# Will this change to a Trainium2 kernel pass its check?

The kernel runs 3 model parts in a row (unet, rnnt, qwen05) on the 8 cores of one Trainium2 chip. It is written with Tile and Bass and kept as a source tree under src/, which a build step joins into one file. The check builds it, runs it in the instruction-level simulator with the race detector on, and compares the outputs with a reference. The source before the change passes.

## The change

~~~diff
--- a/src/common/columns.py
+++ b/src/common/columns.py
@@ -1,7 +1,4 @@
 from src.common.arena import BF16
-def load_rows(k, rows, sources):
-    for i, src in enumerate(sources):
-        k.nc.sync.dma_start(out=rows[i : i + 1, 0 : src.shape[-1]], in_=src)
 def to_columns(k, s, cols, rows, bank):
     n, width = rows.shape
     view = k.arena.banks(bank).bitcast(BF16)[0:width, 0:n]
--- a/src/common/kernel.py
+++ b/src/common/kernel.py
@@ -2,12 +2,14 @@
 from src.common import consts
 from src.common import exchange
 from src.common import order
+from src.common import stream
 class Kernel:
     def __init__(self, tc, ins, outs):
         self.tc, self.nc, self.ins, self.outs = tc, tc.nc, ins, outs
         self.arena = arena.Arena(tc)
         self.lines = order.Lines(tc)
         self.c = consts.Consts(self, 0)
+        self.stream, self.pid = stream.Stream(self), self.nc.sync.partition_id()
         self.x = exchange.Exchange(self)
     def group(self, prefix):
         return {n.removeprefix(prefix): x for n, x in self.ins.items() if n.startswith(prefix)}
--- /dev/null
+++ b/src/common/stream.py
@@ -0,0 +1,28 @@
+from typing import NamedTuple
+RING = 12
+class Load(NamedTuple):
+    tensor: object
+    out: object
+    source: object
+def whole(tensor, source):
+    return Load(tensor, tensor[:], source)
+class Stream:
+    def __init__(self, k):
+        self.tc, self.queue = k.tc, k.nc.sync
+        self.ring = [k.tc.alloc_semaphore(f"load{i}") for i in range(RING)]
+        self.gate, self.opened, self.turn = k.tc.alloc_semaphore("gate"), 0, 0
+    def open(self, inst):
+        inst.then_inc(self.gate, 1)
+        self.opened += 1
+    def send(self, loads):
+        done, counts = {}, {}
+        with self.tc.tile_critical(done=done):
+            if self.opened:
+                self.queue.wait_ge(self.gate, self.opened)
+            for load in loads:
+                sem = self.ring[self.turn % RING]
+                self.turn += 1
+                self.queue.dma_start(out=load.out, in_=load.source).then_inc(sem, 16)
+                counts[sem] = counts.get(sem, 0) + 16
+                done.setdefault((sem, counts[sem]), []).append(load.tensor[:])
+
--- a/src/qwen05/ffn.py
+++ b/src/qwen05/ffn.py
@@ -11,6 +11,8 @@
             for b, wt in enumerate((w.gate, w.up)):
                 for t in range(cf.KT):
                     mm = nc.tensor.matmul(ps[0:n, b, :], lhsT=wt[:, t, lo : lo + n], rhs=p.ht[:, t, :], start=t == 0, stop=t == cf.KT - 1)
+                    if m == b == t == 0:
+                        k.stream.open(mm)
                 s.pe.up(mm)
         for m, (lo, n) in enumerate(cf.HT):
             ps, sg = pairs[m % 4], p.sg[m % 2]
@@ -41,10 +43,6 @@
             s.pe.up(mm)
             s.dve.wait(s.pe, b + 1)
             s.dve.up(nc.vector.tensor_add(p.x[:, cols], ps[0:64, b, 0 : cf.HALF], p.x[:, cols]))
-def run(k, p, w):
-    up(k, p, w)
-    down(k, p, w)
-    fold(k, p)
 def finish(k, p):
     k.nc.vector.tensor_copy(p.h[:], p.x[:])
     k.x.gather(p.slots[:], p.h[:], "R t c -> S t R c")
--- /dev/null
+++ b/src/qwen05/layer.py
@@ -0,0 +1,15 @@
+from src.qwen05 import attention as att
+from src.qwen05 import ffn
+from src.qwen05 import norm
+def attention(k, p, w, i):
+    norm.run(k, p, 2 * i)
+    att.run(k, p, w, i)
+def up(k, p, w, i):
+    norm.run(k, p, 2 * i + 1)
+    ffn.up(k, p, w)
+def down(k, p, w):
+    ffn.down(k, p, w)
+    ffn.fold(k, p)
+def finish(k, p):
+    ffn.finish(k, p)
+
--- a/src/qwen05/load.py
+++ b/src/qwen05/load.py
@@ -1,28 +1,30 @@
 from concourse import bass
-def weights(k, w, i):
-    s, ins = k.nc.sync, k.group("qwen05_")
-    pid = s.partition_id() % 7
-    tiles = "(k p) c -> p k c"
+from src.common.stream import Load, whole
+TILES = "(k p) c -> p k c"
+def heads(k):
+    return k.pid % 7
+def attention(k, w, i):
+    ins, loads = k.group("qwen05_"), []
     for j in range(2):
-        s.dma_start(out=w.q[:, :, j * 64 : j * 64 + 64], in_=ins["w_q"][i].rearrange(tiles, p=128)[:, :, bass.ds(pid * 64 + 448 * j, 64)])
-    s.dma_start(out=w.k[:], in_=ins["w_k"][i].rearrange(tiles, p=128))
-    s.dma_start(out=w.v[:], in_=ins["w_v"][i].rearrange(tiles, p=128))
+        loads.append(Load(w.q, w.q[:, :, j * 64 : j * 64 + 64], ins["w_q"][i].rearrange(TILES, p=128)[:, :, bass.ds(heads(k) * 64 + 448 * j, 64)]))
+    loads += [whole(w.k, ins["w_k"][i].rearrange(TILES, p=128)), whole(w.v, ins["w_v"][i].rearrange(TILES, p=128))]
     for j in range(2):
-        s.dma_start(out=w.o[64 * j : 64 * j + 64, :, :], in_=ins["w_o"][i, 448 * j : 448 * j + 448, :].rearrange("(r d) c -> d r c", d=64))
-    for t, n in ((w.gate, "w_gate"), (w.up, "w_up")):
-        s.dma_start(out=t[:], in_=ins[n][i].rearrange(tiles, p=128))
-    s.dma_start(out=w.down[:, 0:4, :], in_=ins["w_down"][i, 0:512, :].rearrange("(m p) c -> p m c", p=128))
-    s.dma_start(out=w.down[0:96, 4, :], in_=ins["w_down"][i, 512:608, :])
+        loads.append(Load(w.o, w.o[64 * j : 64 * j + 64, :, :], ins["w_o"][i, 448 * j : 448 * j + 448, :].rearrange("(r d) c -> d r c", d=64)))
+    return loads
+def mlp(k, w, i):
+    ins = k.group("qwen05_")
+    loads = [whole(t, ins[n][i].rearrange(TILES, p=128)) for t, n in ((w.gate, "w_gate"), (w.up, "w_up"))]
+    loads.append(Load(w.down, w.down[:, 0:4, :], ins["w_down"][i, 0:512, :].rearrange("(m p) c -> p m c", p=128)))
+    loads.append(Load(w.down, w.down[0:96, 4, :], ins["w_down"][i, 512:608, :]))
+    return loads
 def vectors(k, p):
-    s, ins = k.nc.sync, k.group("qwen05_")
-    pid = s.partition_id() % 7
+    ins, loads = k.group("qwen05_"), []
     for i in range(2):
         for j in range(2):
-            s.dma_start(out=p.rows[2 * i : 2 * i + 1, j * 64 : j * 64 + 64], in_=ins["b_q"][i : i + 1, bass.ds(pid * 64 + 448 * j, 64)])
-        s.dma_start(out=p.rows[2 * i + 1 : 2 * i + 2, :], in_=ins["b_k"][i : i + 1, :])
-        s.dma_start(out=p.bv[:, i, :], in_=ins["b_v"][i].partition_broadcast(128))
+            loads.append(Load(p.rows, p.rows[2 * i : 2 * i + 1, j * 64 : j * 64 + 64], ins["b_q"][i : i + 1, bass.ds(heads(k) * 64 + 448 * j, 64)]))
+        loads.append(Load(p.rows, p.rows[2 * i + 1 : 2 * i + 2, :], ins["b_k"][i : i + 1, :]))
+        loads.append(Load(p.bv, p.bv[:, i, :], ins["b_v"][i].partition_broadcast(128)))
     for n, (name, i) in enumerate((("g_a", 0), ("g_m", 0), ("g_a", 1), ("g_m", 1))):
-        s.dma_start(out=p.gains[:, n, :], in_=ins[name][i].partition_broadcast(64))
-    for t, n in zip(p.angles, ("cos", "sin")):
-        s.dma_start(out=t[:], in_=ins[n][:, :].rearrange("(i p) c -> p i c", p=128))
+        loads.append(Load(p.gains, p.gains[:, n, :], ins[name][i].partition_broadcast(64)))
+    return loads + [whole(t, ins[n][:, :].rearrange("(i p) c -> p i c", p=128)) for t, n in zip(p.angles, ("cos", "sin"))]
 
--- a/src/qwen05/plan.py
+++ b/src/qwen05/plan.py
@@ -12,7 +12,7 @@
     def __init__(self, k, tables, work):
         put = Cursor(k.arena, tables)
         self.mask, self.perm = put("q_mask", [128, 128], BF16), put("q_perm", [128, 128], BF16)
-        self.perm16 = put("q_perm16", [128, 16], F32)
+        self.same = put("q_same", [128, 16], F32)
         self.fold = put("q_fold", [128, 4, 64], BF16)
         self.cos, self.sin = put("q_cos", [128, 512], BF16), put("q_sin", [128, 512], BF16)
         self.gains = put("q_gains", [64, 4, cf.C], BF16)
--- a/src/qwen05/tables.py
+++ b/src/qwen05/tables.py
@@ -4,26 +4,35 @@
 from src.common.arena import BF16
 from src.qwen05 import config as cf
 ALU = mybir.AluOpType
-def run(k, p):
-    nc, g = k.nc, k.nc.gpsimd
-    g.memset(p.mask[:], 0.0)
-    g.affine_select(out=p.mask[:], in_=p.mask[:], pattern=[[-1, 128]], compare_op=ALU.is_ge, fill=cf.MASKED, base=0, channel_multiplier=1)
-    for b in range(4):
-        g.tensor_copy(p.perm[:, b * 32 : b * 32 + 32], k.c.ident[:, (b ^ 1) * 32 : (b ^ 1) * 32 + 32])
-    g.memset(p.fold[:], 0.0)
-    same = p.perm16[:]
-    nc.vector.tensor_reduce(out=same, in_=k.c.ident32[:].rearrange("p (r s) -> p s r", s=16), axis=mybir.AxisListType.X, op=ALU.add)
-    for i in range(4):
-        g.tensor_copy(p.fold[:, i, 16 * i : 16 * i + 16], same)
-    with order.section(k, pe=[p.rows, k.c.ident, k.arena.pairs[3]], dve=[p.cols, k.arena.pairs[3]]) as s:
-        columns.to_columns(k, s, p.cols[:], p.rows[:], 7)
-    for i in (0, 2):
-        nc.vector.tensor_scalar_mul(p.cols[:, i : i + 1], p.cols[:, i : i + 1], 0.125)
-    for src, wide, out, signs in ((p.angles[0], p.angles4[0], p.cos, (1, 1)), (p.angles[1], p.angles4[1], p.sin, (-1, 1))):
+def fixed(k, p):
+    g = k.nc.gpsimd
+    with order.section(k, pool=[p.mask, p.perm, p.fold, k.c.ident, k.c.ident32, p.same]) as s:
+        s.pool.up(g.memset(p.mask[:], 0.0))
         for b in range(4):
-            nc.vector.tensor_scalar_mul(wide[:, :, b, :], src[:], float(signs[b % 2]))
-        ps = k.arena.banks(6).bitcast(BF16)
+            s.pool.up(g.tensor_copy(p.perm[:, b * 32 : b * 32 + 32], k.c.ident[:, (b ^ 1) * 32 : (b ^ 1) * 32 + 32]))
+        s.pool.up(g.memset(p.fold[:], 0.0))
+        s.pool.up(g.tensor_copy(p.same[:], k.c.ident32[:, 0:16]))
+        s.pool.own()
+        for r in range(1, 8):
+            s.pool.up(g.tensor_tensor(out=p.same[:], in0=p.same[:], in1=k.c.ident32[:, 16 * r : 16 * r + 16], op=ALU.add))
+            s.pool.own()
+        s.pool.up(g.affine_select(out=p.mask[:], in_=p.mask[:], pattern=[[-1, 128]], compare_op=ALU.is_ge, fill=cf.MASKED, base=0, channel_multiplier=1))
         for i in range(4):
-            nc.tensor.transpose(ps[:, i * 128 : i * 128 + 128], wide[:, i, :, :].rearrange("p b c -> p (b c)"), k.c.ident[:])
-        nc.vector.tensor_copy(out[:], ps[:, 0:512])
+            s.pool.up(g.tensor_copy(p.fold[:, i, 16 * i : 16 * i + 16], p.same[:]))
+def loaded(k, p):
+    nc, v, pairs = k.nc, k.nc.vector, k.arena.pairs
+    dve = [p.cols, *p.angles, *p.angles4, p.cos, p.sin, *pairs[2:]]
+    with order.section(k, pe=[p.rows, k.c.ident, *p.angles4, *pairs[2:]], dve=dve) as s:
+        s.dve.wait(s.dve, columns.to_columns(k, s, p.cols[:], p.rows[:], 7))
+        for i in (0, 2):
+            s.dve.up(v.tensor_scalar_mul(p.cols[:, i : i + 1], p.cols[:, i : i + 1], 0.125))
+        for n, (src, wide, out, signs) in enumerate(((p.angles[0], p.angles4[0], p.cos, (1, 1)), (p.angles[1], p.angles4[1], p.sin, (-1, 1)))):
+            for b in range(4):
+                count = s.dve.up(v.tensor_scalar_mul(wide[:, :, b, :], src[:], float(signs[b % 2])))
+            s.pe.wait(s.dve, count)
+            ps = k.arena.banks(5 + n).bitcast(BF16)
+            for i in range(4):
+                mm = nc.tensor.transpose(ps[:, i * 128 : i * 128 + 128], wide[:, i, :, :].rearrange("p b c -> p (b c)"), k.c.ident[:])
+            s.dve.wait(s.pe, s.pe.up(mm))
+            s.dve.up(v.tensor_copy(out[:], ps[:, 0:512]))
 
--- a/src/rnnt/layer.py
+++ b/src/rnnt/layer.py
@@ -1,12 +1,14 @@
 from src.rnnt import drive
 from src.rnnt import lstm
 from src.rnnt import mlp
-def run(k, p, y, yrows, x):
+def first(k, p, y, yrows):
     drive.first_state(k, p)
     drive.drive(k, p, y, yrows)
     lstm.run(k, p)
+def second(k, p, x):
     mlp.project(k, p)
     mlp.up(k, p)
     mlp.down(k, p, x)
+def store(k, p):
     mlp.store(k, p)
 
--- a/src/rnnt/load.py
+++ b/src/rnnt/load.py
@@ -1,14 +1,18 @@
+from src.common.stream import Load, whole
 from src.rnnt.config import VECTORS
-def run(k, p):
-    s, ins = k.nc.sync, k.group("rnnt_")
-    at = 0
+def matrix(w, source):
+    rows = source[:, :].rearrange("(k p) c -> k p c", p=128)
+    return [Load(w, w[:, t, :], rows[t]) for t in range(w.shape[1])]
+def first(k, p):
+    ins, loads, at = k.group("rnnt_"), [], 0
     for name, n in VECTORS:
-        s.dma_start(out=p.rows[at : at + n, :], in_=ins[name][:].rearrange("(m p) -> m p", p=128))
+        loads.append(Load(p.rows, p.rows[at : at + n, :], ins[name][:].rearrange("(m p) -> m p", p=128)))
         at += n
     for i, n in enumerate(("b_o", "b_mdown")):
-        s.dma_start(out=p.bias[:, i, :], in_=ins[n][:].partition_broadcast(64))
-    for t, n in zip(p.hc, ("h0", "c0")):
-        s.dma_start(out=t[:], in_=ins[n][:, :])
-    for w, n in ((p.w_in, "w_in"), (p.w_back, "w_back"), (p.w_o, "w_o"), (p.w_up, "w_mup"), (p.w_down, "w_mdown")):
-        s.dma_start(out=w[:], in_=ins[n][:, :].rearrange("(k p) c -> p k c", p=128))
+        loads.append(Load(p.bias, p.bias[:, i, :], ins[n][:].partition_broadcast(64)))
+    loads += [whole(t, ins[n][:, :]) for t, n in zip(p.hc, ("h0", "c0"))]
+    return loads + matrix(p.w_in, ins["w_in"])
+def second(k, p):
+    ins = k.group("rnnt_")
+    return [x for w, n in ((p.w_back, "w_back"), (p.w_o, "w_o"), (p.w_up, "w_mup"), (p.w_down, "w_mdown")) for x in matrix(w, ins[n])]
 
--- a/src/rnnt/lstm.py
+++ b/src/rnnt/lstm.py
@@ -4,8 +4,9 @@
 ACTF = mybir.ActivationFunctionType
 def preload(k, p, i):
     for bank, (m0, m1) in zip(cf.BANKS[i % 2], cf.GROUPS):
-        k.nc.tensor.matmul(
+        mm = k.nc.tensor.matmul(
             k.arena.banks(bank)[:, 0 : (m1 - m0) * 16], lhsT=k.c.ident32[:], rhs=p.drive[:, i, m0:m1, :].rearrange("p m s -> p (m s)"), start=True, stop=False)
+    return mm
 def recur(k, p, state, bank, m0, m1):
     ps = k.arena.banks(bank)
     for m in range(m0, m1):
@@ -17,7 +18,7 @@
     act = [p.sig, p.cand, p.out, p.sigo, p.cell, *pairs]
     dve = [p.sig, p.cand, p.out, p.sigo, p.cell, p.fc, p.ig, p.trail]
     with order.section(k, pe=[p.w_back, p.drive, p.state0, p.trail, k.c.ident32, *pairs], act=act, dve=dve) as s:
-        preload(k, p, 0)
+        k.stream.open(preload(k, p, 0))
         for i in range(cf.STEPS):
             banks = cf.BANKS[i % 2]
             state = (lambda t: p.trail[:, t, i * 16 - 16 : i * 16]) if i else (lambda t: p.state0[:, t * 16 : t * 16 + 16])
--- a/src/schedule.py
+++ b/src/schedule.py
@@ -1,36 +1,45 @@
 from src.common.kernel import Kernel
-from src.qwen05 import attention as qwen_attention
-from src.qwen05 import ffn as qwen_ffn
+from src.qwen05 import layer as qwen_layer
 from src.qwen05 import load as qwen_load
-from src.qwen05 import norm as qwen_norm
 from src.qwen05 import plan as qwen_plan
 from src.qwen05 import tables as qwen_tables
 from src.rnnt import layer as rnnt_layer
 from src.rnnt import load as rnnt_load
 from src.rnnt import plan as rnnt_plan
 from src.unet import layer as unet_layer
+from src.unet import leave as unet_leave
 from src.unet import load as unet_load
 from src.unet import plan as unet_plan
+KB = 1024
 def run(tc, ins, outs):
-    k, kb = Kernel(tc, ins, outs), 1024
-    u = unet_plan.Plan(k, 14 * kb, 111 * kb)
-    unet_load.run(k, u)
-    unet_layer.run(k, u)
-    r = rnnt_plan.Plan(k, 29 * kb, 111 * kb)
-    rnnt_load.run(k, r)
-    q = qwen_plan.Plan(k, 2 * kb, 75 * kb)
-    w = qwen_plan.Weights(k, 160 * kb, 0), qwen_plan.Weights(k, 29 * kb, 1)
-    print("ends", [e / kb for e in (k.c.end, u.weights_end, u.end, r.weights_end, r.end, q.tables_end, q.end, w[0].end, w[1].end)])
-    rnnt_layer.run(k, r, u.y, u.yrows, q.x)
-    qwen_load.vectors(k, q)
-    qwen_tables.run(k, q)
-    qwen_load.weights(k, w[0], 0)
-    for i in range(2):
-        if i:
-            qwen_load.weights(k, w[1], 1)
-        qwen_norm.run(k, q, 2 * i)
-        qwen_attention.run(k, q, w[i], i)
-        qwen_norm.run(k, q, 2 * i + 1)
-        qwen_ffn.run(k, q, w[i])
-    qwen_ffn.finish(k, q)
+    k = Kernel(tc, ins, outs)
+    u = unet_plan.Plan(k, 14 * KB, 111 * KB)
+    r = rnnt_plan.Plan(k, 29 * KB, 111 * KB)
+    q = qwen_plan.Plan(k, 2 * KB, 75 * KB)
+    w = qwen_plan.Weights(k, 160 * KB, 0), qwen_plan.Weights(k, 29 * KB, 1)
+    send = k.stream.send
+    def during(stage):
+        if stage == "conv1":
+            send(unet_load.second(k, u) + qwen_load.vectors(k, q))
+            qwen_tables.fixed(k, q)
+        elif stage == "conv2":
+            send(rnnt_load.first(k, r))
+            qwen_tables.loaded(k, q)
+        elif stage == "project":
+            send(rnnt_load.second(k, r) + qwen_load.attention(k, w[0], 0))
+    send(unet_load.first(k, u))
+    unet_layer.run(k, u, during)
+    rnnt_layer.first(k, r, u.y, u.yrows)
+    send(qwen_load.mlp(k, w[0], 0))
+    unet_leave.store(k, u)
+    rnnt_layer.second(k, r, q.x)
+    qwen_layer.attention(k, q, w[0], 0)
+    rnnt_layer.store(k, r)
+    qwen_layer.up(k, q, w[0], 0)
+    send(qwen_load.attention(k, w[1], 1) + qwen_load.mlp(k, w[1], 1))
+    qwen_layer.down(k, q, w[0])
+    qwen_layer.attention(k, q, w[1], 1)
+    qwen_layer.up(k, q, w[1], 1)
+    qwen_layer.down(k, q, w[1])
+    qwen_layer.finish(k, q)
 
--- a/src/unet/attention.py
+++ b/src/unet/attention.py
@@ -1,16 +1,21 @@
 from concourse import mybir
 from src.common import attend
+from src.common import columns
 from src.common import order
 from src.unet import config as cf
 ALU, ACTF = mybir.AluOpType, mybir.ActivationFunctionType
 def project(k, p):
     nc, pairs = k.nc, k.arena.pairs
-    pe = [p.wq, p.wk, p.wv, p.every, *pairs[:3]]
-    with order.section(k, pe=pe, act=[pairs[0], p.q, p.bq8], dve=[*pairs[1:3], p.k, p.v, p.qcols, p.bv]) as s:
+    pe = [p.qrows, k.c.ident, p.wq, p.wk, p.wv, p.every, *pairs]
+    with order.section(k, pe=pe, act=[pairs[0], p.q, p.bq8], dve=[*pairs[1:], p.k, p.v, p.qcols, p.bq8, p.bv]) as s:
+        s.dve.wait(s.dve, columns.to_columns(k, s, p.qcols[:], p.qrows[:], 7))
+        s.act.wait(s.dve, s.dve.up(nc.vector.tensor_scalar_mul(p.bq8[:], p.qcols[:, 0:1], 0.125)))
         for w, pair, line in ((p.wq, pairs[0], s.act), (p.wk, pairs[1], s.dve)):
             for t in range(cf.KT):
                 for b in range(2):
                     mm = nc.tensor.matmul(pair[:, b, 0 : cf.HALF], lhsT=w[:, t, :], rhs=p.every[:, t, b * cf.HALF : (b + 1) * cf.HALF], start=t == 0, stop=t == cf.KT - 1)
+                    if pair is pairs[0] and t == b == 0:
+                        k.stream.open(mm)
             line.wait(s.pe, s.pe.up(mm))
         two = "p (b c) -> p b c"
         s.act.up(nc.scalar.activation(out=p.q[:].rearrange(two, b=2), in_=pairs[0][:, :, 0 : cf.HALF], func=ACTF.Identity, scale=0.125, bias=p.bq8[:]))
--- a/src/unet/conv.py
+++ b/src/unet/conv.py
@@ -7,6 +7,9 @@
                 lo, hi = b * cf.HALF, b * cf.HALF + cf.HALF
                 lo, hi = (max(lo, 1), hi) if j == 0 else (lo, min(hi, cf.T - 1)) if j == 2 else (lo, hi)
                 out = pair[0:80, b, lo - b * cf.HALF : hi - b * cf.HALF]
-                mm = k.nc.tensor.matmul(out, lhsT=w[:, j, t, :], rhs=h[:, t, lo + j - 1 : hi + j - 1], start=n == 0, stop=n == 3 * cf.KT - 1)
+                mm = k.nc.tensor.matmul(
+                    out, lhsT=w[:, j, t, :], rhs=h[:, t, lo + j - 1 : hi + j - 1], start=n == 0, stop=n == 3 * cf.KT - 1)
+                if n == b == 0:
+                    k.stream.open(mm)
         s.pe.up(mm)
 
--- a/src/unet/enter.py
+++ b/src/unet/enter.py
@@ -3,8 +3,8 @@
 from src.common.arena import BF16
 def run(k, p):
     nc, v, pairs = k.nc, k.nc.vector, k.arena.pairs
-    pe = [p.xs, p.rows, p.qrows, k.c.ident, pairs[0], pairs[3]]
-    with order.section(k, pe=pe, dve=[pairs[0], pairs[3], p.x, p.cols, p.qcols, p.bq8, p.pend]) as s:
+    pe = [p.xs, p.rows, k.c.ident, pairs[0], pairs[3]]
+    with order.section(k, pe=pe, dve=[pairs[0], pairs[3], p.x, p.cols, p.pend]) as s:
         ps = k.arena.banks(0).bitcast(BF16)
         for n in range(6):
             mm = nc.tensor.transpose(ps[0:80, n * 128 : n * 128 + 128], p.xs[:, n, :], k.c.ident[:])
@@ -12,6 +12,4 @@
         s.dve.up(v.tensor_copy(p.x[:].rearrange("c (p n) -> c n p", n=6), ps[0:80, 0:768].rearrange("c (n p) -> c n p", n=6)))
         s.dve.wait(s.dve, columns.to_columns(k, s, p.cols[:], p.rows[:], 7))
         s.dve.up(v.tensor_add(p.pend[:], p.col["b_c1c"], p.col["time"]))
-        s.dve.wait(s.dve, columns.to_columns(k, s, p.qcols[:], p.qrows[:], 6))
-        s.dve.up(v.tensor_scalar_mul(p.bq8[:], p.qcols[:, 0:1], 0.125))
 
--- a/src/unet/layer.py
+++ b/src/unet/layer.py
@@ -3,16 +3,18 @@
 from src.unet import enter
 from src.unet import leave
 from src.unet import norms
-def run(k, p):
+def run(k, p, during):
     pairs = k.arena.pairs
     enter.run(k, p)
     norms.first(k, p)
     conv.run(k, p.w1, p.every, pairs[0])
+    during("conv1")
     norms.second(k, p, pairs[0])
     conv.run(k, p.w2, p.every, pairs[1])
+    during("conv2")
     norms.third(k, p, pairs[1])
     attention.project(k, p)
+    during("project")
     attention.heads(k, p)
     leave.run(k, p)
-    leave.store(k, p)
 
--- a/src/unet/load.py
+++ b/src/unet/load.py
@@ -1,17 +1,19 @@
 from concourse import bass
-from src.common import columns
+from src.common.stream import Load, whole
 from src.unet import config as cf
-def run(k, p):
-    s, ins = k.nc.sync, k.group("unet_")
-    s.dma_start(out=p.xs[:], in_=ins["x"][:, :].rearrange("(p n) c -> p n c", n=6))
-    columns.load_rows(k, p.rows, [ins[n][0:1, :] if n == "time" else ins[n][:].unsqueeze(0) for n in cf.GAINS])
-    for w, n in ((p.w1, "w_c1"), (p.w2, "w_c2")):
-        s.dma_start(out=w[:], in_=ins[n][:, :, :].rearrange("j (p k) c -> p j k c", k=5))
-    pair = (s.partition_id() % 5) * cf.PAIR
-    s.dma_start(out=p.bv[:], in_=ins["b_v"][bass.ds(pair, cf.PAIR)].partition_broadcast(128))
-    for i, n in enumerate("qk"):
-        s.dma_start(out=p.qrows[i : i + 1, :], in_=ins["b_" + n][bass.ds(pair, cf.PAIR)].unsqueeze(0))
+TILES = "(p k) c -> p k c"
+def first(k, p):
+    ins = k.group("unet_")
+    loads = [whole(p.xs, ins["x"][:, :].rearrange("(p n) c -> p n c", n=6))]
+    for i, n in enumerate(cf.GAINS):
+        loads.append(Load(p.rows, p.rows[i : i + 1, :], ins[n][0:1, :] if n == "time" else ins[n][:].unsqueeze(0)))
+    return loads + [whole(p.w1, ins["w_c1"][:, :, :].rearrange("j (p k) c -> p j k c", k=cf.KT))]
+def second(k, p):
+    ins, pair = k.group("unet_"), (k.pid % 5) * cf.PAIR
+    loads = [whole(p.w2, ins["w_c2"][:, :, :].rearrange("j (p k) c -> p j k c", k=cf.KT))]
+    loads += [Load(p.qrows, p.qrows[i : i + 1, :], ins["b_" + n][bass.ds(pair, cf.PAIR)].unsqueeze(0)) for i, n in enumerate("qk")]
+    loads.append(whole(p.bv, ins["b_v"][bass.ds(pair, cf.PAIR)].partition_broadcast(128)))
     for w, n in ((p.wq, "w_q"), (p.wk, "w_k"), (p.wv, "w_v")):
-        s.dma_start(out=w[:], in_=ins[n][:, :].rearrange("(p k) c -> p k c", k=5)[:, :, bass.ds(pair, cf.PAIR)])
-    s.dma_start(out=p.wo[:], in_=ins["w_o"][:, :].rearrange("(r p) c -> p r c", p=128))
+        loads.append(whole(w, ins[n][:, :].rearrange(TILES, k=cf.KT)[:, :, bass.ds(pair, cf.PAIR)]))
+    return loads + [whole(p.wo, ins["w_o"][:, :].rearrange("(r p) c -> p r c", p=128))]
 
~~~

## Review

The diff moves the loads of the three load.py modules into a Stream with a ring of 12 semaphores and a gate counter, and reorders the three models in src/schedule.py. Beyond the diff, nothing of src/ has been printed yet. Which files does src/ hold, and under which names?

~~~text
$ wc -l src/*
    1 src/NAME
  206 src/build.py
   29 src/common/arena.py
   62 src/common/attend.py
    9 src/common/columns.py
   26 src/common/consts.py
   15 src/common/exchange.py
   32 src/common/groupnorm.py
   13 src/common/kernel.py
   31 src/common/order.py
   10 src/common/softmax.py
    6 src/main.py
   65 src/qwen05/attention.py
   12 src/qwen05/config.py
   53 src/qwen05/ffn.py
   27 src/qwen05/load.py
   26 src/qwen05/norm.py
   44 src/qwen05/plan.py
   28 src/qwen05/tables.py
   12 src/rnnt/config.py
   31 src/rnnt/drive.py
   11 src/rnnt/layer.py
   13 src/rnnt/load.py
   44 src/rnnt/lstm.py
   63 src/rnnt/mlp.py
   30 src/rnnt/plan.py
   35 src/schedule.py
   18 src/shards.py
   43 src/unet/attention.py
   10 src/unet/config.py
   11 src/unet/conv.py
   16 src/unet/enter.py
   17 src/unet/layer.py
   29 src/unet/leave.py
   16 src/unet/load.py
   36 src/unet/norms.py
   35 src/unet/plan.py
 1165 total
~~~

The listing gave 37 files, with arena.py and order.py in src/common and a plan.py in each model folder. The change loads tensors much earlier, so bytes may be shared by two live tiles. Where is each tile placed, and by which cursor calls?

~~~text
$ grep -rnE 'put\(|Cursor|put\.|_end =|self\.end =|def put|alloc_' src
src/qwen05/plan.py:1:from src.common.arena import BF16, Cursor, F32
src/qwen05/plan.py:5:        put = Cursor(k.arena, at)
src/qwen05/plan.py:6:        self.q, self.k, self.v = (put(f"q{i}_w{n}", [128, 7, 128], BF16) for n in "qkv")
src/qwen05/plan.py:7:        self.o = put(f"q{i}_wo", [128, 7, cf.C], BF16)
src/qwen05/plan.py:8:        self.gate, self.up = put(f"q{i}_wg", [128, 7, cf.HID], BF16), put(f"q{i}_wu", [128, 7, cf.HID], BF16)
src/qwen05/plan.py:9:        self.down = put(f"q{i}_wd", [128, 5, cf.C], BF16)
src/qwen05/plan.py:10:        self.end = put.at
src/qwen05/plan.py:13:        put = Cursor(k.arena, tables)
src/qwen05/plan.py:14:        self.mask, self.perm = put("q_mask", [128, 128], BF16), put("q_perm", [128, 128], BF16)
src/qwen05/plan.py:15:        self.perm16 = put("q_perm16", [128, 16], F32)
src/qwen05/plan.py:16:        self.fold = put("q_fold", [128, 4, 64], BF16)
src/qwen05/plan.py:17:        self.cos, self.sin = put("q_cos", [128, 512], BF16), put("q_sin", [128, 512], BF16)
src/qwen05/plan.py:18:        self.gains = put("q_gains", [64, 4, cf.C], BF16)
src/qwen05/plan.py:19:        self.bv = put("q_bv", [128, 2, 128], BF16)
src/qwen05/plan.py:20:        self.rows, self.cols = put("q_rows", [4, 128], BF16), put("q_cols", [128, 4], F32)
src/qwen05/plan.py:21:        self.tables_end = put.at
src/qwen05/plan.py:22:        put = Cursor(k.arena, work)
src/qwen05/plan.py:23:        self.angles = [put(f"q_angle{i}", [128, 4, 32], BF16) for i in range(2)]
src/qwen05/plan.py:24:        self.angles4 = [put(f"q_angle4{i}", [128, 4, 4, 32], BF16) for i in range(2)]
src/qwen05/plan.py:25:        self.x, self.h = put("q_x", [64, cf.C], F32), put("q_h", [64, cf.C], BF16)
src/qwen05/plan.py:26:        self.sq, self.norm = put("q_sq", [64, cf.C], BF16), put("q_norm", [64, 8], F32)
src/qwen05/plan.py:27:        self.hrows, self.ht = put("q_hrows", [128, 4, cf.C], BF16), put("q_ht", [128, 7, 512], BF16)
src/qwen05/plan.py:28:        self.raw = [put(f"q_raw{i}", [128, 512], BF16) for i in range(2)]
src/qwen05/plan.py:29:        self.t1 = [put(f"q_t1{i}", [128, 512], BF16) for i in range(2)]
src/qwen05/plan.py:30:        self.t2 = [put(f"q_t2{i}", [128, 512], BF16) for i in range(2)]
src/qwen05/plan.py:31:        self.qk = [put(f"q_qk{i}", [128, 512], BF16) for i in range(2)]
src/qwen05/plan.py:32:        self.v = put("q_v", [128, 4, 128], BF16)
src/qwen05/plan.py:33:        self.p = [put(f"q_p{i}", [128, 512], BF16) for i in range(2)]
src/qwen05/plan.py:34:        self.pt = [put(f"q_pt{i}", [128, 512], BF16) for i in range(2)]
src/qwen05/plan.py:35:        self.soft = put("q_soft", [128, 8, 4], F32)
src/qwen05/plan.py:36:        self.mix = [put(f"q_mix{t}", [128, 128], BF16) for t in range(4)]
src/qwen05/plan.py:37:        self.mixes = put("q_mixes", [64, 8, 128], BF16)
src/qwen05/plan.py:38:        self.mixt = put("q_mixt", [128, 7, 64], BF16)
src/qwen05/plan.py:39:        self.sg = [put(f"q_sg{i}", [128, 512], F32) for i in range(2)]
src/qwen05/plan.py:40:        self.hid = put("q_hid", [128, 5, 512], BF16)
src/qwen05/plan.py:41:        self.part = [put(f"q_part{i}", [128, cf.C], BF16) for i in range(4)]
src/qwen05/plan.py:42:        self.parts = put("q_parts", [128, 4, cf.C], BF16)
src/qwen05/plan.py:43:        self.slots = put("q_slots", [64, 8, cf.C], BF16)
src/qwen05/plan.py:44:        self.end = put.at
src/common/arena.py:9:        self.slab = self.nc.alloc_sbuf_tensor("arena", [128, SIZE], mybir.dt.uint8)
(105 lines in all)
~~~

The listing gave src/common/order.py with 31 lines, and the changed sections call its up, wait and own methods. How does a section make its first and last instructions depend on other tiles, and how are counts returned?

~~~text
$ cat -n src/common/order.py | sed -n '1,31p'
1	from contextlib import contextmanager
2	class Line:
3	    def __init__(self, tc, engine, name):
4	        self.engine, self.sem, self.n = engine, tc.alloc_semaphore(name), 0
5	    def up(self, inst):
6	        inst.then_inc(self.sem, 1)
7	        self.n += 1
8	        return self.n
9	    def wait(self, other, n):
10	        if n > 0:
11	            self.engine.wait_ge(other.sem, n)
12	    def own(self):
13	        self.wait(self, self.n)
14	class Lines:
15	    def __init__(self, tc):
16	        nc = tc.nc
17	        self.pe, self.act, self.dve = Line(tc, nc.tensor, "pe"), Line(tc, nc.scalar, "act"), Line(tc, nc.vector, "dve")
18	        self.pool = Line(tc, nc.gpsimd, "pool")
19	        self.early = []
20	    def finished(self, line, n, *tensors):
21	        self.early.append((line, n, tensors))
22	@contextmanager
23	def section(k, **uses):
24	    done, lines = {}, k.lines
25	    lines.early = []
26	    for name in uses:
27	        getattr(lines, name).n = 0
28	    with k.tc.tile_critical(done=done):
29	        yield lines
30	        for line, n, tensors in [(getattr(lines, e), getattr(lines, e).n, t) for e, t in uses.items()] + lines.early:
31	            done.setdefault((line.sem, n), []).extend(t[:] for t in tensors)
~~~

order.py zeroes only the counts of the lines a section names and hands tile_critical a done map of semaphore counts to tensors; the placement print stopped at 40 of 105 lines, so rnnt and unet are still missing. How does tile_critical treat done?

~~~text
$ grep -rnE 'tile_critical|done=|done:|done\b.*sem|critical.*(clear|semaphore)|same queue|in order.*queue|queue.*in order' docs
(library or docs, not printed)
~~~

docs/trainium-docs/programming-models/02-tile.md lines 118 to 160 were pointed to: a value in done is relative to where its section begins, which lets several sections use one semaphore. What does Tile wait for when several loads of one send share a ring semaphore?

~~~text
$ cat -n docs/trainium-docs/programming-models/02-tile.md | sed -n '116,176p'
(library or docs, not printed)
~~~

02-tile.md lines 145 to 171 showed that tensors placed by alloc_sbuf_tensor_at on shared bytes under different names count as aliases, whose accesses Tile orders except between the instructions inside one body; and that, with done=, listing true values is left to the kernel. Hazards: A early loads over live unet tiles; B ring counts shared inside one send; C gate blocking the sync queue; D PSUM banks 5 to 7. Where do the unet and rnnt tiles lie?

~~~text
$ grep -rnE '^ +put = |put\((f?"[^q]|[^f"])|^(KT|KO|GAINS|VECTORS|C|T|S|PAIR|STEPS|HALF|HID|COLS|SIZE|MT)\b.*=|def (put|__call__)' src
src/qwen05/config.py:1:T = 512
src/qwen05/config.py:2:C = 896
src/qwen05/config.py:3:KT = 7
src/qwen05/config.py:6:HALF = 448
src/qwen05/config.py:9:HID = 608
src/qwen05/plan.py:5:        put = Cursor(k.arena, at)
src/qwen05/plan.py:13:        put = Cursor(k.arena, tables)
src/qwen05/plan.py:22:        put = Cursor(k.arena, work)
src/common/arena.py:5:SIZE = 206 * 1024
src/common/arena.py:25:    def __call__(self, name, shape, dtype):
src/common/consts.py:7:        self.ident32 = put("ident32", [128, 128], F32)
src/common/consts.py:8:        self.ident = put("ident", [128, 128], BF16)
src/common/consts.py:9:        self.ones32 = put("ones32", [128, 128], F32)
src/common/consts.py:10:        self.ones = put("ones", [128, 1], BF16)
src/common/consts.py:11:        self.groups = put("groups", [80, 80], F32)
src/common/consts.py:12:        self.neg_half = put("neg_half", [128, 1], F32)
src/common/consts.py:13:        self.eps = {e: put(f"eps{e}", [128, 1], F32) for e in (1e-5, 1e-6)}
src/rnnt/config.py:1:C = 640
src/rnnt/config.py:2:HALF = 320
src/rnnt/config.py:3:KT = 5
src/rnnt/config.py:5:STEPS = 4
src/rnnt/config.py:12:VECTORS = (("b_in", 20), ("b_mup", 10), ("g_m", 5), ("b_m", 5))
src/rnnt/plan.py:6:        put = Cursor(k.arena, weights)
src/rnnt/plan.py:7:        self.w_in, self.w_back = put("r_win", [128, 5, 2560], BF16), put("r_wback", [128, 5, 2560], BF16)
src/rnnt/plan.py:8:        self.w_o = put("r_wo", [128, 5, 640], BF16)
src/rnnt/plan.py:9:        self.w_up, self.w_down = put("r_wup", [128, 5, 1280], BF16), put("r_wdown", [128, 10, 640], BF16)
src/rnnt/plan.py:11:        put = Cursor(k.arena, work)
src/rnnt/plan.py:12:        self.rows, self.cols = put("r_rows", [COUNT, 128], BF16), put("r_cols", [128, COUNT], F32)
src/rnnt/plan.py:13:        self.bias = put("r_bias", [64, 2, 640], BF16)
src/rnnt/plan.py:14:        self.hc = [put("r_h0", [16, 640], BF16), put("r_c0", [16, 640], BF16)]
src/rnnt/plan.py:15:        self.state0, self.cell = put("r_state0", [128, 80], BF16), put("r_cell", [128, 80], F32)
src/rnnt/plan.py:16:        self.drive = put("r_drive", [128, 4, 20, 16], F32)
src/rnnt/plan.py:17:        self.sig, self.sigo = put("r_sig", [128, 160], F32), put("r_sigo", [128, 80], F32)
src/rnnt/plan.py:18:        self.cand, self.out = put("r_cand", [128, 80], F32), put("r_out", [128, 80], F32)
src/rnnt/plan.py:19:        self.fc, self.ig = put("r_fc", [128, 80], F32), put("r_ig", [128, 80], F32)
src/rnnt/plan.py:20:        self.trail = put("r_trail", [128, 5, 64], BF16)
src/rnnt/plan.py:21:        self.xb, self.x1 = put("r_xb", [64, 2, 320], F32), put("r_x1", [64, 2, 320], F32)
src/rnnt/plan.py:22:        self.stats, self.mv, self.w = put("r_stats", [64, 2, 6], F32), put("r_mv", [64, 2], F32), put("r_w", [64, 4], F32)
src/rnnt/plan.py:23:        self.hn, self.h = put("r_hn", [64, 640], BF16), put("r_h", [128, 5, 64], BF16)
src/rnnt/plan.py:24:        self.hid = put("r_hid", [128, 10, 64], BF16)
(73 lines in all)
~~~

The print stopped before src/unet/plan.py, but placed r_win first at 29 KB and r_rows, r_cols, r_bias, r_h0, r_c0 first at 111 KB, and VECTORS gives 4 names, so rnnt first sends 4 + 2 + 2 + 5 = 13 loads over 12 semaphores. Which unet tiles lie on those bytes from 14 KB and 111 KB?

~~~text
$ cat -n src/unet/plan.py | sed -n '1,35p'
1	from src.common.arena import BF16, Cursor, F32
2	from src.unet import config as cf
3	class Plan:
4	    def __init__(self, k, weights, work):
5	        put = Cursor(k.arena, weights)
6	        self.w1, self.w2 = put("u_w1", [128, 3, 5, 80], BF16), put("u_w2", [128, 3, 5, 80], BF16)
7	        self.wq, self.wk, self.wv = (put(f"u_w{n}", [128, 5, 128], BF16) for n in "qkv")
8	        self.wo = put("u_wo", [128, 5, 640], BF16)
9	        self.bv = put("u_bv", [128, 128], BF16)
10	        self.weights_end = put.at
11	        put = Cursor(k.arena, work)
12	        self.xs = put("u_xs", [128, 6, 80], BF16)
13	        self.rows = put("u_rows", [len(cf.GAINS), 80], BF16)
14	        self.qrows = put("u_qrows", [2, 128], BF16)
15	        self.cols, self.qcols = put("u_cols", [80, 10], F32), put("u_qcols", [128, 2], F32)
16	        self.bq8, self.pend = put("u_bq8", [128, 1], F32), put("u_pend", [80, 1], F32)
17	        self.stats, self.mv, self.w = put("u_stats", [80, 2, 6], F32), put("u_mv", [80, 2], F32), put("u_w", [80, 8], F32)
18	        self.x = put("u_x", [80, 768], F32)
19	        self.h = put("u_h", [80, 768], BF16)
20	        self.every = put("u_every", [128, 5, 768], BF16)
21	        self.res = put("u_res", [80, 8, 96], F32)
22	        self.q, self.k, self.v = put("u_q", [128, 768], BF16), put("u_k", [128, 768], BF16), put("u_v", [128, 6, 128], BF16)
23	        self.p = [put(f"u_p{i}", [128, 768], BF16) for i in range(2)]
24	        self.pt = [put(f"u_pt{i}", [128, 768], BF16) for i in range(2)]
25	        self.soft = put("u_soft", [128, 12, 4], F32)
26	        self.mix = [put(f"u_mix{t}", [128, 128], BF16) for t in range(6)]
27	        self.mixes, self.mixt = put("u_mixes", [96, 8, 128], BF16), put("u_mixt", [128, 5, 96], BF16)
28	        self.resid = put("u_resid", [128, 5, 96], F32)
29	        self.y = put("u_y", [128, 5, 96], BF16)
30	        self.yrows = put("u_yrows", [96, 640], BF16)
31	        self.slots = put("u_slots", [96, 8, 640], BF16)
32	        self.end = put.at
33	        self.resid_d = k.nc.dram_tensor("u_resid_d", [640, 96], F32)
34	        self.col = {n: self.cols[:, i : i + 1] for i, n in enumerate(cf.GAINS)}
35	        self.norm = [self.stats, self.mv, self.w, self.cols]
~~~

src/unet/plan.py lines 12 to 18 start at the work address with u_xs 960, u_rows, u_qrows 256, u_cols 40 and u_x 3072 bytes per partition, while r_rows, r_cols and r_bias appear to follow one another from the same 111 KB. How does the Cursor advance and place a tile: upwards from its start, with what alignment?

~~~text
$ cat -n src/common/arena.py | sed -n '1,29p'
1	from concourse import mybir
2	F32, BF16 = mybir.dt.float32, mybir.dt.bfloat16
3	BYTES = {F32: 4, BF16: 2}
4	BANK = 512
5	SIZE = 206 * 1024
6	class Arena:
7	    def __init__(self, tc):
8	        self.nc = tc.nc
9	        self.slab = self.nc.alloc_sbuf_tensor("arena", [128, SIZE], mybir.dt.uint8)
10	        self.base = self.nc.sbuf_base - SIZE
11	        self.pairs = [self.nc.alloc_psum_tensor(f"banks{i}", [128, 2, BANK], F32) for i in range(4)]
12	        self.names = {}
13	    def place(self, name, shape, dtype, at):
14	        size = BYTES[dtype]
15	        for n in shape[1:]:
16	            size *= n
17	        assert at % 32 == 0 and at + size <= SIZE, (name, at, size)
18	        self.names[name] = (at, size)
19	        return self.nc.alloc_sbuf_tensor_at(name, list(shape), dtype, offset=self.base + at)
20	    def banks(self, n):
21	        return self.pairs[n // 2][:, n % 2, :]
22	class Cursor:
23	    def __init__(self, arena, at):
24	        self.arena, self.at = arena, at
25	    def __call__(self, name, shape, dtype):
26	        t = self.arena.place(name, shape, dtype, self.at)
27	        size = self.arena.names[name][1]
28	        self.at += -(-size // 32) * 32
29	        return t
~~~

The diff gives the rnnt plan the starts 29 KB and 111 KB; the definition of COUNT was not shown. Does src/rnnt/plan.py take its work cursor directly from the 111 KB argument, or does it move r_bias, r_h0 and r_c0 elsewhere?

~~~text
$ cat -n src/rnnt/plan.py | sed -n '1,30p'
1	from src.common.arena import BF16, Cursor, F32
2	from src.rnnt.config import VECTORS
3	COUNT = sum(n for _, n in VECTORS)
4	class Plan:
5	    def __init__(self, k, weights, work):
6	        put = Cursor(k.arena, weights)
7	        self.w_in, self.w_back = put("r_win", [128, 5, 2560], BF16), put("r_wback", [128, 5, 2560], BF16)
8	        self.w_o = put("r_wo", [128, 5, 640], BF16)
9	        self.w_up, self.w_down = put("r_wup", [128, 5, 1280], BF16), put("r_wdown", [128, 10, 640], BF16)
10	        self.weights_end = put.at
11	        put = Cursor(k.arena, work)
12	        self.rows, self.cols = put("r_rows", [COUNT, 128], BF16), put("r_cols", [128, COUNT], F32)
13	        self.bias = put("r_bias", [64, 2, 640], BF16)
14	        self.hc = [put("r_h0", [16, 640], BF16), put("r_c0", [16, 640], BF16)]
15	        self.state0, self.cell = put("r_state0", [128, 80], BF16), put("r_cell", [128, 80], F32)
16	        self.drive = put("r_drive", [128, 4, 20, 16], F32)
17	        self.sig, self.sigo = put("r_sig", [128, 160], F32), put("r_sigo", [128, 80], F32)
18	        self.cand, self.out = put("r_cand", [128, 80], F32), put("r_out", [128, 80], F32)
19	        self.fc, self.ig = put("r_fc", [128, 80], F32), put("r_ig", [128, 80], F32)
20	        self.trail = put("r_trail", [128, 5, 64], BF16)
21	        self.xb, self.x1 = put("r_xb", [64, 2, 320], F32), put("r_x1", [64, 2, 320], F32)
22	        self.stats, self.mv, self.w = put("r_stats", [64, 2, 6], F32), put("r_mv", [64, 2], F32), put("r_w", [64, 4], F32)
23	        self.hn, self.h = put("r_hn", [64, 640], BF16), put("r_h", [128, 5, 64], BF16)
24	        self.hid = put("r_hid", [128, 10, 64], BF16)
25	        self.yrows, self.slots = put("r_yrows", [64, 640], BF16), put("r_slots", [64, 8, 640], BF16)
26	        self.end = put.at
27	        at, self.col = 0, {}
28	        for name, n in VECTORS:
29	            self.col[name] = self.cols[:, at : at + n]
30	            at += n
~~~

Both work areas start at 111 KB; with 32-byte rounding u_qrows ends at 960 + 160 + 256 = 1376 after starting at 1120, inside r_bias at 416 to 2976. Hazard B remains: how does the simulator judge a wait that increments of two DMAs on one semaphore can meet, and reads of another tensor's bytes?

~~~text
$ grep -rnE '[Ss]emaphore race|different increments|another tensor|other tensor'"'"'s|stale (read|bytes|data)|overwritten by|last written (by|as)|wait.* (could|can|may) be (met|satisfied|reached)' lib/concourse
(library or docs, not printed)
~~~

bass_interp_rust.pyi line 462 was pointed to: by default the simulator raises on a read of unwritten bytes or another tensor's. Those lines did not show how shared ring semaphores are judged. What does that stub file say of semaphores, increments and waits in race detection?

~~~text
$ grep -rnE '([Rr]ac(e|y|ing)\b.*([Ss]em|incre|wait|queue|DMA))|(([Ss]em|incre|wait|queue|DMA).*[Rr]ac(e|y|ing|es)\b)|another tensor|[Ii]ncrements? .*order' lib/concourse/bass_interp_rust.pyi
(library or docs, not printed)
~~~

bass_interp_rust.pyi line 462 again shows the raise on another tensor's bytes, and nothing on semaphore rules. In the docs, how does the race detector treat two DMAs in flight that increment one semaphore while a wait asks for the lower of the two counts?

~~~text
$ grep -rnE '[Ss]emaphore[- ][Rr]ac|SemaphoreRace|[Rr]ace detector.*(sem|wait|incre|DMA)|(share|same|one) semaphore.*(DMA|16)|(DMAs|16).*(share|same|one) semaphore|in.flight.*same semaphore' docs/trainium-docs
(library or docs, not printed)
~~~

05-dma-engines.md line 152 showed that, with two DMAs in flight on one semaphore, a wait for the lower count can pass before the first DMA has landed; it did not show how the detector reports this. Hazards A and B both stand on read lines; the outcome depends on which the check meets first. Which result does the check give?

## Verdict

1. The change replaces Tile-tracked loads with Stream.send: raw DMAs, 12 ring semaphores, done values per load and a gate.
2. Ring: the conv1 send holds 8 unet loads and 14 qwen vector loads, 22 over 12 semaphores. Load 0 (w2) and load 12 (a b_q row of layer 1) share one semaphore in one section, listed at 16 and 32. No wait stands between them in send. By 02-tile.md, Tile adds no waits between the instructions of a body (line 118), and the kernel has to list true values (line 168). By 05-dma-engines.md line 152, the wait for w2 before conv2 can pass on increments of both DMAs. This should fire first in program order.
3. Memory: unet and rnnt work both start at 111 KB. r_bias takes bytes 416 to 2976; u_qrows takes 1120 to 1376, and u_cols and part of u_x also lie inside r_bias. The conv2 send writes r_bias before attention.project transposes u_qrows. Tile orders the accesses, yet the bytes then belong to another tensor. This is a certain bad read if the run gets there.
4. The unet weights end below 29 KB (15296 bytes from 14 KB), so r_win is clear of them.
5. Open: the gate against other sync-queue work, such as that in leave.py, and PSUM banks 5 to 7 were not read.
6. Step 2 weighs most, as its wait precedes the conv2 send: likely a semaphore race.

Forecast: semaphore race.

## The check

~~~text
tile_stack_unet_rnnt_qwen05.py: 36 modules, 1061 lines
E   concourse.bass_interp.WorkerRaceCondition: Worker process crashed during simulation: 3 (exit code 1), 4 (exit code 1), 6 (exit code 1), 7 (exit code 1), 8 (exit code 1)
E   Worker 3 raised bass_rust.SemaphoreRace: PE (I-4554) waits for semaphore $105 load0 >= 32, which can be met by SP (I-364) (incremented it to 32) and also by SP (I-376) (incremented it to 48): on hardware the wait may pass after either.
E   (The other workers' errors are in this exception's `raised`, and on stderr.)
1 failed
~~~

## Finding the cause

The check named load0: PE's wait for 32 can be met by SP I-364 and also by SP I-376, since send reuses a ring semaphore after 12 loads inside one section. Hazard A still stands behind it. Which unet lines use the tiles low in the work area, after conv2?

~~~text
$ grep -rnE 'p\.(x|h|xs|rows|qrows|cols|qcols|bq8|pend|stats|mv|w|col|norm)\b|during|^def ' src/unet
src/unet/layer.py:6:def run(k, p, during):
src/unet/layer.py:11:    during("conv1")
src/unet/layer.py:14:    during("conv2")
src/unet/layer.py:17:    during("project")
src/unet/leave.py:3:def run(k, p):
src/unet/leave.py:25:def store(k, p):
src/unet/conv.py:3:def run(k, w, h, pair):
src/unet/enter.py:4:def run(k, p):
src/unet/enter.py:6:    pe = [p.xs, p.rows, k.c.ident, pairs[0], pairs[3]]
src/unet/enter.py:7:    with order.section(k, pe=pe, dve=[pairs[0], pairs[3], p.x, p.cols, p.pend]) as s:
src/unet/enter.py:10:            mm = nc.tensor.transpose(ps[0:80, n * 128 : n * 128 + 128], p.xs[:, n, :], k.c.ident[:])
src/unet/enter.py:12:        s.dve.up(v.tensor_copy(p.x[:].rearrange("c (p n) -> c n p", n=6), ps[0:80, 0:768].rearrange("c (n p) -> c n p", n=6)))
src/unet/enter.py:13:        s.dve.wait(s.dve, columns.to_columns(k, s, p.cols[:], p.rows[:], 7))
src/unet/enter.py:14:        s.dve.up(v.tensor_add(p.pend[:], p.col["b_c1c"], p.col["time"]))
src/unet/attention.py:7:def project(k, p):
src/unet/attention.py:9:    pe = [p.qrows, k.c.ident, p.wq, p.wk, p.wv, p.every, *pairs]
src/unet/attention.py:10:    with order.section(k, pe=pe, act=[pairs[0], p.q, p.bq8], dve=[*pairs[1:], p.k, p.v, p.qcols, p.bq8, p.bv]) as s:
src/unet/attention.py:11:        s.dve.wait(s.dve, columns.to_columns(k, s, p.qcols[:], p.qrows[:], 7))
src/unet/attention.py:12:        s.act.wait(s.dve, s.dve.up(nc.vector.tensor_scalar_mul(p.bq8[:], p.qcols[:, 0:1], 0.125)))
src/unet/attention.py:21:        s.act.up(nc.scalar.activation(out=p.q[:].rearrange(two, b=2), in_=pairs[0][:, :, 0 : cf.HALF], func=ACTF.Identity, scale=0.125, bias=p.bq8[:]))
src/unet/attention.py:22:        s.dve.up(nc.vector.tensor_scalar(out=p.k[:].rearrange(two, b=2), in0=pairs[1][:, :, 0 : cf.HALF], scalar1=p.qcols[:, 1:2], scalar2=None, op0=ALU.add))
src/unet/attention.py:32:def items(p):
src/unet/attention.py:41:def heads(k, p):
src/unet/load.py:5:def first(k, p):
src/unet/load.py:7:    loads = [whole(p.xs, ins["x"][:, :].rearrange("(p n) c -> p n c", n=6))]
src/unet/load.py:9:        loads.append(Load(p.rows, p.rows[i : i + 1, :], ins[n][0:1, :] if n == "time" else ins[n][:].unsqueeze(0)))
src/unet/load.py:11:def second(k, p):
src/unet/load.py:14:    loads += [Load(p.qrows, p.qrows[i : i + 1, :], ins["b_" + n][bass.ds(pair, cf.PAIR)].unsqueeze(0)) for i, n in enumerate("qk")]
src/unet/norms.py:7:def halves(t):
src/unet/norms.py:9:def banks(pair):
src/unet/norms.py:11:def send(k, p):
src/unet/norms.py:12:    k.x.gather(p.every[:], p.h[:].rearrange_multi_partition("(p k) t -> p k t", k=cf.KT), PATTERN)
src/unet/norms.py:13:def open_section(k, p, source):
src/unet/norms.py:15:    small = [*p.norm, last, k.c.groups]
src/unet/norms.py:16:    return order.section(k, pe=small, dve=[*small, *source], pool=[p.w, k.c.neg_half], act=[p.w, p.h, *source])
src/unet/norms.py:17:def first(k, p):
src/unet/norms.py:18:    with open_section(k, p, [p.x]) as s:
src/unet/norms.py:19:        groupnorm.run(k, s, halves(p.x), halves(p.h), p, p.col["g_r1"], p.col["b_r1"], ACTF.Silu, 7)
src/unet/norms.py:21:def second(k, p, pair):
src/unet/norms.py:22:    with open_section(k, p, [pair, p.pend]) as s:
(48 lines in all)
~~~

The uses after conv2 listed so far are qrows, qcols and bq8 in attention.project lines 10 to 22, and no such tile in heads or leave; norms.third was cut off. Which of p.x, p.h and p.cols does norms.third use, and does it come before project?

~~~text
$ cat -n src/unet/norms.py | sed -n '1,36p'
1	from concourse import mybir
2	from src.common import groupnorm
3	from src.common import order
4	from src.unet import config as cf
5	ALU, ACTF = mybir.AluOpType, mybir.ActivationFunctionType
6	PATTERN = "R p k t -> S (R p) k t"
7	def halves(t):
8	    return [t[:, 0 : cf.HALF], t[:, cf.HALF : cf.T]]
9	def banks(pair):
10	    return [pair[0:80, b, 0 : cf.HALF] for b in range(2)]
11	def send(k, p):
12	    k.x.gather(p.every[:], p.h[:].rearrange_multi_partition("(p k) t -> p k t", k=cf.KT), PATTERN)
13	def open_section(k, p, source):
14	    last = k.arena.pairs[3]
15	    small = [*p.norm, last, k.c.groups]
16	    return order.section(k, pe=small, dve=[*small, *source], pool=[p.w, k.c.neg_half], act=[p.w, p.h, *source])
17	def first(k, p):
18	    with open_section(k, p, [p.x]) as s:
19	        groupnorm.run(k, s, halves(p.x), halves(p.h), p, p.col["g_r1"], p.col["b_r1"], ACTF.Silu, 7)
20	    send(k, p)
21	def second(k, p, pair):
22	    with open_section(k, p, [pair, p.pend]) as s:
23	        groupnorm.run(k, s, banks(pair), halves(p.h), p, p.col["g_r2"], p.col["b_r2"], ACTF.Silu, 7, pending=p.pend[:])
24	    send(k, p)
25	def third(k, p, pair):
26	    with open_section(k, p, [p.x, pair, p.res]) as s:
27	        for part, conv in zip(halves(p.x), banks(pair)):
28	            n = s.dve.up(k.nc.vector.scalar_tensor_tensor(out=part, in0=conv, scalar=p.col["b_c2c"], in1=part, op0=ALU.add, op1=ALU.add))
29	        s.dve.wait(s.dve, n)
30	        groupnorm.run(k, s, halves(p.x), halves(p.h), p, p.col["g_at"], p.col["b_at"], ACTF.Identity, 7)
31	        s.act.up(k.nc.scalar.activation(
32	            out=p.res[:].rearrange("c r (n s) -> c n r s", s=16), in_=p.x[:].rearrange("c (n r s) -> c n r s", n=6, s=16),
33	            func=ACTF.Identity, bias=p.col["b_o"], scale=1.0))
34	    send(k, p)
35	    k.x.scatter(p.resid_d[:, :], p.res[:], "R c S t -> S (R c) t")
36	    k.nc.sync.dma_start(out=p.resid[:], in_=p.resid_d[:, :].rearrange("(k p) t -> p k t", p=128))
~~~

The sync queue's other work in leave is still unread. Which tiles and queues does src/unet/leave.py use in run and store, beside the gated sends?

~~~text
$ cat -n src/unet/leave.py | sed -n '1,29p'
1	from src.common import order
2	from src.common.arena import BF16
3	def run(k, p):
4	    nc, banks, pairs = k.nc, k.arena.banks, k.arena.pairs
5	    pe = [p.mixes, p.mixt, p.wo, p.y, k.c.ident, *pairs[:2]]
6	    with order.section(k, pe=pe, dve=[p.mixt, p.resid, p.y, p.yrows, *pairs[:2]]) as s:
7	        ps = banks(0).bitcast(BF16)
8	        for r in range(5):
9	            mm = nc.tensor.transpose(ps[:, r * 96 : r * 96 + 96], p.mixes[:, r, :], k.c.ident[0:96, 0:96])
10	        s.dve.wait(s.pe, s.pe.up(mm))
11	        s.pe.wait(s.dve, s.dve.up(nc.vector.tensor_copy(p.mixt[:].rearrange("p r t -> p (r t)"), ps[:, 0:480])))
12	        for m in range(5):
13	            for r in range(5):
14	                mm = nc.tensor.matmul(banks(2)[:, m * 96 : m * 96 + 96], lhsT=p.wo[:, r, m * 128 : m * 128 + 128], rhs=p.mixt[:, r, :], start=r == 0, stop=r == 4)
15	        s.dve.wait(s.pe, s.pe.up(mm))
16	        flat = "p m t -> p (m t)"
17	        n = s.dve.up(nc.vector.tensor_add(p.y[:].rearrange(flat), banks(2)[:, 0:480], p.resid[:].rearrange(flat)))
18	        s.finished(s.dve, n, p.y)
19	        s.pe.wait(s.dve, n)
20	        ps = banks(1).bitcast(BF16)
21	        for m in range(5):
22	            mm = nc.tensor.transpose(ps[0:96, m * 128 : m * 128 + 128], p.y[:, m, :], k.c.ident[:])
23	        s.dve.wait(s.pe, s.pe.up(mm))
24	        s.dve.up(nc.vector.tensor_copy(p.yrows[:], ps[0:96, 0:640]))
25	def store(k, p):
26	    k.x.gather(p.slots[:], p.yrows[:], "R t c -> S t R c")
27	    rows = k.outs[0][:, :].rearrange("(n c s) f -> n s c f", c=8, s=16)
28	    for n in range(6):
29	        k.nc.sync.dma_start(out=rows[n], in_=p.slots[n * 16 : n * 16 + 16, :, :])
~~~

norms.third, ahead of project, uses p.x, p.h and p.cols, so r_bias, which shares bytes with p.x and p.cols, is unsafe ahead of it; leave.run uses none of them, and leave.store writes output on sync. Next, which lines touch part, parts, slots and yrows, given that rnnt store now follows qwen attention of layer 0?

~~~text
$ grep -rnE 'p\.(part|parts|slots|yrows|hid)\b' src
src/qwen05/ffn.py:7:    with order.section(k, pe=[w.gate, w.up, p.ht, *pairs], act=[*pairs, *p.sg], dve=[*pairs, *p.sg, p.hid]) as s:
src/qwen05/ffn.py:24:            s.dve.up(nc.vector.tensor_mul(p.hid[0:n, m, :], sg[0:n, :], ps[0:n, 1, :]))
src/qwen05/ffn.py:27:    with order.section(k, pe=[p.hid, w.down, *pairs], act=[*pairs], dve=[*pairs]) as s:
src/qwen05/ffn.py:32:                    mm = nc.tensor.matmul(ps[:, b, 0 : cf.HALF], lhsT=p.hid[0:n, m, i * 128 : i * 128 + 128], rhs=w.down[0:n, m, cols], start=m == 0, stop=m == 4)
src/qwen05/ffn.py:34:                s.finished(line, line.up(copy(p.part[i][:, cols], ps[:, b, 0 : cf.HALF])), p.part[i])
src/qwen05/ffn.py:35:    k.x.move([(p.parts[:, i, :], p.part[i][:]) for i in range(cf.TILES)], p.parts[:], rearrange="R (S s) c -> S (R s) c")
src/qwen05/ffn.py:38:    with order.section(k, pe=[p.fold, p.parts, ps], dve=[ps, p.x]) as s:
src/qwen05/ffn.py:42:                mm = nc.tensor.matmul(ps[0:64, b, 0 : cf.HALF], lhsT=p.fold[:, i, :], rhs=p.parts[:, i, cols], start=i == 0, stop=i == cf.TILES - 1)
src/qwen05/ffn.py:48:    k.x.gather(p.slots[:], p.h[:], "R t c -> S t R c")
src/qwen05/ffn.py:51:        k.nc.sync.dma_start(out=rows[n], in_=p.slots[n * 16 : n * 16 + 16, :, :])
src/rnnt/mlp.py:29:    with order.section(k, pe=[p.hn, p.h, p.w_up, k.c.ident, *pairs[1:]], act=[p.cols, p.hid, *pairs[2:]], dve=[p.cols, p.h, p.hid, *pairs[1:]]) as s:
src/rnnt/mlp.py:47:                s.act.up(a.activation(out=p.hid[:, m, :], in_=ps, func=ACTF.Relu, bias=bias, scale=1.0))
src/rnnt/mlp.py:49:                s.dve.up(v.tensor_scalar(out=p.hid[:, m, :], in0=ps, scalar1=bias, scalar2=0.0, op0=ALU.add, op1=ALU.max))
src/rnnt/mlp.py:52:    with order.section(k, pe=[p.w_down, p.hid, pair], dve=[pair, p.xb, p.yrows, x], act=[x, p.yrows]) as s:
src/rnnt/mlp.py:53:        s.dve.wait(s.pe, s.pe.up(rows(k, pair, p.w_down, p.hid, cf.UP)))
src/rnnt/mlp.py:54:        n = s.dve.up(nc.vector.tensor_add(p.yrows[:].rearrange("t (b c) -> t b c", b=2), pair[0 : cf.ROWS, :, 0 : cf.HALF], p.xb[:]))
src/rnnt/mlp.py:56:        s.act.up(nc.scalar.copy(x[:, 640:896], p.yrows[:, 0:256]))
src/rnnt/mlp.py:58:        s.dve.up(nc.vector.tensor_copy(x[:, 0:640], p.yrows[:]))
src/rnnt/mlp.py:60:    k.x.gather(p.slots[:], p.yrows[:], "R t c -> S t R c")
src/rnnt/mlp.py:63:        k.nc.sync.dma_start(out=rows[n], in_=p.slots[n * 16 : n * 16 + 16, :, :])
src/unet/leave.py:6:    with order.section(k, pe=pe, dve=[p.mixt, p.resid, p.y, p.yrows, *pairs[:2]]) as s:
src/unet/leave.py:24:        s.dve.up(nc.vector.tensor_copy(p.yrows[:], ps[0:96, 0:640]))
src/unet/leave.py:26:    k.x.gather(p.slots[:], p.yrows[:], "R t c -> S t R c")
src/unet/leave.py:29:        k.nc.sync.dma_start(out=rows[n], in_=p.slots[n * 16 : n * 16 + 16, :, :])
~~~

The users of part, parts, slots and yrows decide whether the rnnt store keeps its bytes. An open point beside it is the queue order between gated sends and other sync work. Which lines of src/ issue work on the sync queue or open the gate?

~~~text
$ grep -rnE 'sync\.|stream\.|self\.queue|send\(' src
src/qwen05/ffn.py:15:                        k.stream.open(mm)
src/qwen05/ffn.py:51:        k.nc.sync.dma_start(out=rows[n], in_=p.slots[n * 16 : n * 16 + 16, :, :])
src/schedule.py:20:    send = k.stream.send
src/schedule.py:23:            send(unet_load.second(k, u) + qwen_load.vectors(k, q))
src/schedule.py:26:            send(rnnt_load.first(k, r))
src/schedule.py:29:            send(rnnt_load.second(k, r) + qwen_load.attention(k, w[0], 0))
src/schedule.py:30:    send(unet_load.first(k, u))
src/schedule.py:33:    send(qwen_load.mlp(k, w[0], 0))
src/schedule.py:39:    send(qwen_load.attention(k, w[1], 1) + qwen_load.mlp(k, w[1], 1))
src/common/stream.py:11:        self.tc, self.queue = k.tc, k.nc.sync
src/common/stream.py:17:    def send(self, loads):
src/common/stream.py:21:                self.queue.wait_ge(self.gate, self.opened)
src/common/stream.py:25:                self.queue.dma_start(out=load.out, in_=load.source).then_inc(sem, 16)
src/common/kernel.py:12:        self.stream, self.pid = stream.Stream(self), self.nc.sync.partition_id()
src/rnnt/lstm.py:21:        k.stream.open(preload(k, p, 0))
src/rnnt/mlp.py:63:        k.nc.sync.dma_start(out=rows[n], in_=p.slots[n * 16 : n * 16 + 16, :, :])
src/unet/leave.py:29:        k.nc.sync.dma_start(out=rows[n], in_=p.slots[n * 16 : n * 16 + 16, :, :])
src/unet/conv.py:13:                    k.stream.open(mm)
src/unet/attention.py:18:                        k.stream.open(mm)
src/unet/norms.py:11:def send(k, p):
src/unet/norms.py:20:    send(k, p)
src/unet/norms.py:24:    send(k, p)
src/unet/norms.py:34:    send(k, p)
src/unet/norms.py:36:    k.nc.sync.dma_start(out=p.resid[:], in_=p.resid_d[:, :].rearrange("(k p) t -> p k t", p=128))
~~~

Those greps showed part, parts and slots of qwen first written in ffn.down and finish, after the rnnt store, so that order is clear; the resid load at norms.py line 36 shares the sync queue with gated sends, and these lines do not settle their order. Does one semaphore per tensor in a send remove the race on load0?

The message names load0: PE waits for 32, and SP I-364 raises it to 32, I-376 to 48. The send at conv1 passes 22 loads, and src/common/stream.py line 23 of send takes the next of 12 ring semaphores for every load. The conv1 send therefore starts its first load (w2) and its thirteenth (a b_q row) on load0 in one section, with done values 16 and 32 counted from entry. Nothing orders the two DMAs, so the wait for w2 can be met by increments of either. The line that set it off is the per-load turn of the ring in Stream.send. Waiting for the total of one tensor's loads on a semaphore of its own leaves one meaning per value; the conv1 send has 12 tensors, which fits the ring.

~~~diff
--- a/src/common/stream.py
+++ b/src/common/stream.py
@@ -15,14 +15,17 @@
         inst.then_inc(self.gate, 1)
         self.opened += 1
     def send(self, loads):
-        done, counts = {}, {}
+        done, groups = {}, {}
+        for load in loads:
+            groups.setdefault(id(load.tensor), []).append(load)
+        assert len(groups) <= RING
         with self.tc.tile_critical(done=done):
             if self.opened:
                 self.queue.wait_ge(self.gate, self.opened)
-            for load in loads:
+            for group in groups.values():
                 sem = self.ring[self.turn % RING]
                 self.turn += 1
-                self.queue.dma_start(out=load.out, in_=load.source).then_inc(sem, 16)
-                counts[sem] = counts.get(sem, 0) + 16
-                done.setdefault((sem, counts[sem]), []).append(load.tensor[:])
+                for load in group:
+                    self.queue.dma_start(out=load.out, in_=load.source).then_inc(sem, 16)
+                done[(sem, 16 * len(group))] = [group[0].tensor[:]]
 
~~~

The SemaphoreRace on load0 should go away. The check likely still fails, with a bad read in norms.third or attention.project: the rnnt loads sent at conv2 lie on u_qrows, u_cols and part of u_x.

~~~text
tile_stack_unet_rnnt_qwen05.py: 36 modules, 1064 lines
E   concourse.bass_interp.WorkerFailure: Worker process crashed during simulation: 1 (exit code 1), 2 (exit code 1), 3 (exit code 1), 4 (exit code 1), 5 (exit code 1), 6 (exit code 1), 7 (exit code 1), 8 (exit code 1)
E   Worker 1 raised RuntimeError: Attempt to read data for sbuf tensor timed_kernel/u_x_131 (id: 32) accessed memory that's potentially conflicting with
E     - timed_kernel/r_bias_162 (debug: Some(OpDebugInfo(OpDebugInfoData { op_name: None, tensorizer_id: None, filename: Some("tile_stack_unet_rnnt_qwen05.py"), lineno: Some(22), bass_funcname: Some("common_arena__Arena.place"), kernel_name: Some("test_tile_stack_unet_rnnt_qwen05:timed_kernel"), 
E     - timed_kernel/r_h0_163 (debug: Some(OpDebugInfo(OpDebugInfoData { op_name: None, tensorizer_id: None, filename: Some("tile_stack_unet_rnnt_qwen05.py"), lineno: Some(22), bass_funcname: Some("common_arena__Arena.place"), kernel_name: Some("test_tile_stack_unet_rnnt_qwen05:timed_kernel"), 
E    [len(self.mem_ids) = 148]
E   caused by RuntimeError: in instruction I-549: OpDebugInfo(OpDebugInfoData { op_name: None, tensorizer_id: None, filename: Some("tile_stack_unet_rnnt_qwen05.py"), lineno: Some(910), bass_funcname: Some("unet_norms__third"), kernel_name: Some("test_tile_stack_unet_rnnt_qwen05:timed_kernel"), 
E   (The other workers' errors are in this exception's `raised`, and on stderr.)
1 failed
~~~

The race on load0 is gone and, as the forecast named, norms.third now reads u_x at bytes written through r_bias and r_h0. Only r_win of the conv2 send lies clear of the unet tiles. Does sending the small rnnt inputs after attention.project, with r_win still at conv2, cure the read?

The message names a read of u_x in norms.third, at bytes written through r_bias and r_h0. Both work areas start at 111 KB: u_x takes offsets 1664 to 4736, r_bias 416 to 2976, r_h0 2976 to 4256. The change sends rnnt_load.first in during("conv2") of src/schedule.py, but src/unet/layer.py calls norms.third after it. For these aliases Tile keeps the traced order: loads first, then the read of lost bytes. norms.py lines 28 to 34 still use u_x, u_cols and u_h, and attention.py lines 11 to 22 u_qrows, u_qcols and u_bq8; the grep over src/unet and leave.py show no later use. From during("project") on, those bytes are free. The matrix r_win starts at 29 KB, above the unet weights, and can stay at conv2. The project send then has 4 + 4 + 4 = 12 tensors.

~~~diff
--- a/src/rnnt/load.py
+++ b/src/rnnt/load.py
@@ -11,7 +11,9 @@
     for i, n in enumerate(("b_o", "b_mdown")):
         loads.append(Load(p.bias, p.bias[:, i, :], ins[n][:].partition_broadcast(64)))
     loads += [whole(t, ins[n][:, :]) for t, n in zip(p.hc, ("h0", "c0"))]
-    return loads + matrix(p.w_in, ins["w_in"])
+    return loads
+def drive(k, p):
+    return matrix(p.w_in, k.group("rnnt_")["w_in"])
 def second(k, p):
     ins = k.group("rnnt_")
     return [x for w, n in ((p.w_back, "w_back"), (p.w_o, "w_o"), (p.w_up, "w_mup"), (p.w_down, "w_mdown")) for x in matrix(w, ins[n])]
--- a/src/schedule.py
+++ b/src/schedule.py
@@ -23,10 +23,10 @@
             send(unet_load.second(k, u) + qwen_load.vectors(k, q))
             qwen_tables.fixed(k, q)
         elif stage == "conv2":
-            send(rnnt_load.first(k, r))
+            send(rnnt_load.drive(k, r))
             qwen_tables.loaded(k, q)
         elif stage == "project":
-            send(rnnt_load.second(k, r) + qwen_load.attention(k, w[0], 0))
+            send(rnnt_load.first(k, r) + rnnt_load.second(k, r) + qwen_load.attention(k, w[0], 0))
     send(unet_load.first(k, u))
     unet_layer.run(k, u, during)
     rnnt_layer.first(k, r, u.y, u.yrows)
~~~

The bad read of u_x should go away, and likely no later read of the unet tiles meets r_bias, r_h0 or r_c0. The check likely passes; the open risk is the order of gated sends and the resid load on the sync queue.

~~~text
tile_stack_unet_rnnt_qwen05.py: 36 modules, 1066 lines
Relative error of output 0 in the simulator: 2.677e-03
Relative error of output 1 in the simulator: 3.638e-03
Relative error of output 2 in the simulator: 4.127e-03
1 passed
~~~

The fix was run again with one part left out at a time (lines of the changed kernel):
- src/common/stream.py:18: needed; without it: E   NameError: name 'groups' is not defined
- src/common/stream.py:22: needed; without it: E   NameError: name 'group' is not defined
- src/common/stream.py:25: needed; without it: E   NameError: name 'counts' is not defined
- src/rnnt/load.py:14: needed; without it: 
- src/schedule.py:26: needed; without it: E   concourse.bass_interp.WorkerFailure: Worker process crashed during simulation: 1 (exit code 1), 3 (exit code 1), 4 (exit code 1), 6 (exit code 1), 7 (exit code 1), 8 (exit code 1)
- src/schedule.py:29: needed; without it: E   concourse.bass_interp.WorkerFailure: Worker process crashed during simulation: 1 (exit code 1), 3 (exit code 1), 4 (exit code 1), 5 (exit code 1), 6 (exit code 1), 7 (exit code 1), 8 (exit code 1)

## Why

In src/common/stream.py, send took the next of 12 ring semaphores for every load. The conv1 send passed 22 loads, so its first (w2) and thirteenth (a b_q row) incremented one semaphore in one section, with no wait between them. The first run raised SemaphoreRace: PE's wait for load0 >= 32 could be met by SP I-364 or I-376. With one semaphore per tensor and its total listed, that message went away; the runs do not separate these two changes.

Then norms.third read u_x at bytes written through r_bias and r_h0, sent at conv2. Sending the small rnnt inputs after attention.project, with r_win kept at conv2, passed.

To carry away: here, two tensors' loads counting on one semaphore within a send failed, as did loading r_bias and r_h0 ahead of norms.third; the source before and the version that passed do neither.

Read before the verdict: src/common/order.py:1-31, docs/trainium-docs/programming-models/02-tile.md:116-176, src/unet/plan.py:1-35, src/common/arena.py:1-29, src/rnnt/plan.py:1-30.
